# Will this change to a Trainium2 kernel pass its check?

The kernel runs 4 model parts in a row (deberta, vae, musicgen, opt350) on the 8 cores of one Trainium2 chip. It is written with Tile and Bass and kept as a source tree under src/, which a build step joins into one file. The check builds it, runs it in the instruction-level simulator with the race detector on, and compares the outputs with a reference. The source before the change passes.

## The change

~~~diff
--- a/src/common/arena.py
+++ b/src/common/arena.py
@@ -3,6 +3,7 @@
 BF, F32 = mybir.dt.bfloat16, mybir.dt.float32
 SIZE = 212_800
 SCRATCH = SIZE - 640
+SPARE = SIZE - 128
 BANK = 512
 PARTS = (0, 3, 6)
 class Psum:
@@ -17,7 +18,7 @@
         ends = (*PARTS[1:], 8)
         self.parts = [stack.enter_context(self.nc.psum_tensor(f"psum{a}", [128, (b - a) * BANK], F32)) for a, b in zip(PARTS, ends)]
         self.psum = Psum()
-        self.scratch = iter([self.place(f"scratch{i}", [1, 1], F32, SCRATCH + 32 * i) for i in range(20)])
+        self.scratch = iter([self.place(f"scratch{i}", [1, 1], F32, SCRATCH + 32 * i) for i in range(16)])
     def place(self, name, shape, dtype, offset):
         width = mybir.dt.size(dtype) if hasattr(mybir.dt, "size") else {BF: 2, F32: 4}[dtype]
         for n in shape[1:]:
--- a/src/common/params.py
+++ b/src/common/params.py
@@ -1,29 +1,32 @@
-from src.common.arena import BF, F32
+from src.common.arena import BF, F32, SPARE
 class Params:
-    def __init__(self, k, layer, vectors, offset, stream):
+    def __init__(self, k, layer, vectors, offset, stream, wide=()):
         self.k = k
         self.first, rows, pieces = {}, 0, []
-        for name, vec in vectors:
+        for name, vec in (v for v in vectors if v[0] not in wide):
             self.first[name] = rows
-            n = vec.shape[0]
-            full, part = divmod(n, 128)
-            if full:
-                pieces.append((slice(rows, rows + full), 128, vec[0:full * 128].rearrange("(a b) -> a b", b=128)))
-            if part:
-                pieces.append((slice(rows + full, rows + full + 1), part, vec[full * 128:n].unsqueeze(0)))
-            rows += full + (part > 0)
+            n = vec.shape[0] // 128
+            pieces.append((slice(rows, rows + n), vec.rearrange("(a b) -> a b", b=128)))
+            rows += n
         assert rows <= 128
-        self.rows = rows
-        self.raw = k.arena.place(f"{layer}_rows", [rows, 128], BF, offset)
-        self.cols = k.arena.place(f"{layer}_cols", [128, rows], F32, offset + 256)
-        if any(width < 128 for _, width, _ in pieces):
-            k.nc.vector.memset(self.raw[:], 0.0)
-        stream.load(self.raw, *((self.raw[at, 0:width], source) for at, width, source in pieces))
+        self.rows, self.wide = rows, len(wide) * 8
+        self.first |= {name: rows + 8 * i for i, name in enumerate(wide)}
+        self.cols = k.arena.place(f"{layer}_cols", [128, rows + self.wide], F32, offset + 256)
+        if rows:
+            self.raw = k.arena.place(f"{layer}_rows", [rows, 128], BF, offset)
+            stream.load(self.raw, *((self.raw[at, :], source) for at, source in pieces))
+        if wide:
+            self.raw_wide = k.arena.place(f"{layer}_wide", [128, len(wide), 8], BF, SPARE if rows else offset)
+            named = dict(vectors)
+            stream.load(self.raw_wide, *((self.raw_wide[:, i, :], named[name].rearrange("(p a) -> p a", a=8)) for i, name in enumerate(wide)))
     def turn(self, bank):
         k = self.k
-        ps = k.arena.bank_bf(bank)[:, 0:self.rows]
-        k.nc.tensor.transpose(ps, self.raw[:], k.consts.eye[0:self.rows, 0:self.rows])
-        k.nc.vector.tensor_copy(self.cols[:], ps)
+        if self.rows:
+            ps = k.arena.bank_bf(bank)[:, 0:self.rows]
+            k.nc.tensor.transpose(ps, self.raw[:], k.consts.eye[0:self.rows, 0:self.rows])
+            k.nc.vector.tensor_copy(self.cols[:, 0:self.rows], ps)
+        if self.wide:
+            k.nc.vector.tensor_copy(self.cols[:, self.rows:], self.raw_wide[:].rearrange("p n a -> p (n a)"))
     def col(self, name, i=0, p0=0, p1=128):
         c = self.first[name] + i
         return self.cols[p0:p1, c:c + 1]
--- a/src/common/rows.py
+++ b/src/common/rows.py
@@ -18,8 +18,6 @@
     dve.after(act, act.up(nc.scalar.activation(r, r, ACT.Exp, scale=-0.5)))
     free = then() if then else None
     centred = lambda x, xn: dve.up(nc.vector.tensor_scalar(xn, x, mean, r, ALU.subtract, ALU.mult))
-    if len(parts) == 1:
-        return [(dve, centred(*parts[0]))] * 2
     if then:
         first = centred(*parts[0])
         dve.after(*free)
@@ -27,16 +25,15 @@
     act.after(dve, dve.up(nc.vector.scalar_tensor_tensor(shift, mean, -1.0, r, ALU.mult, ALU.mult)))
     x, xn = parts[1]
     return [(dve, centred(*parts[0])), (act, act.up(nc.scalar.activation(xn, x, ACT.Identity, bias=shift, scale=r)))]
-def turn(k, s, xn, hT, gain, bias, ready, banks, same=False):
+def turn(k, s, xn, hT, gain, bias, ready, banks):
     nc, t, steps = k.nc, xn.shape[0], {}
     ranges = (range(SPLIT), range(SPLIT, 8))
     views = [k.arena.bank_bf(b)[:, 0:len(r) * t].rearrange("p (a t) -> p a t", t=t) for b, r in zip(banks, ranges)]
+    for step in ready:
+        s.pe.after(*step)
     for part, blocks in enumerate(ranges):
         for a in blocks:
-            if a in (0, 4):
-                s.pe.after(*ready[a // 4])
-            c = 128 * (a % 4 if same else a)
-            mm = nc.tensor.transpose(views[part][:, a - blocks[0], :], xn[:, c:c + 128], k.consts.eye[0:t, 0:t])
+            mm = nc.tensor.transpose(views[part][:, a - blocks[0], :], xn[:, a:1024:8], k.consts.eye[0:t, 0:t])
         s.pe.up(mm)
     for part, (e, blocks) in enumerate(zip((s.dve, s.act), ranges)):
         e.after(s.pe, s.pe.n - 1 + part)
--- a/src/common/stream.py
+++ b/src/common/stream.py
@@ -10,7 +10,6 @@
                 self.engine.dma_start(out=out, in_=in_).then_inc(sem, 16)
     def hold(self, tensor):
         self.engine.keepalive_nop([self.engine.lower_ap(tensor)])
-    def rows(self, tensor, source, first=0):
-        blocks = source.shape[0] // 128
-        self.load(tensor, (tensor[:, first:first + blocks, :], source.rearrange("(a p) c -> p a c", p=128)))
+    def rows(self, tensor, source, wide=False):
+        self.load(tensor, (tensor[:], source.rearrange("(p a) c -> p a c" if wide else "(a p) c -> p a c", p=128)))
 
--- a/src/musicgen/attention.py
+++ b/src/musicgen/attention.py
@@ -54,8 +54,8 @@
     banks = [k.arena.bank(n) for n in range(2)]
     parts = [(x, m.xn[:, 512 * n:512 * n + 512]) for n, x in enumerate(banks)]
     return turned(k, s, m, which, rows.normalize(k, s, list(zip(banks, ready)), parts, m.small, then, between))
-def turned(k, s, m, which, parts, same=False):
-    return rows.turn(k, s, m.xn, m.hT, k.mp.span("g_" + which, KB), k.mp.span("b_" + which, KB), parts, (2, 3), same)
+def turned(k, s, m, which, parts):
+    return rows.turn(k, s, m.xn, m.hT, k.mp.span("g_" + which, KB), k.mp.span("b_" + which, KB), parts, (2, 3))
 def finish(k, s, m, pe, dve, act):
     s.pe.last(m.xn, m.hT, k.consts.eye, k.arena.psum, *pe)
     s.dve.last(m.xn, m.hT, m.small, k.mp.cols, k.arena.psum, *dve)
@@ -66,13 +66,13 @@
         for n in range(2):
             nc.tensor.matmul(k.arena.bank(n), k.consts.eye[:], source[:], start=True, stop=True)
         keep_warm(k, 7, 6)
-        parts = rows.normalize(k, s, [(source[:], None)], [(source[:], m.xn[:, 0:512])], m.small)
-        ready = turned(k, s, m, "a", parts, same=True)
+        parts = rows.normalize(k, s, [(source[:], None)], [(source[:], m.xn[:, 512 * n:512 * n + 512]) for n in range(2)], m.small)
+        ready = turned(k, s, m, "a", parts)
         kept = list(project(k, s, m, ready, ((4, "q", m.qT, False), (5, "k", m.kT, False), (6, "v", m.v, True))))
         attend(k, s, m, m.kT, m.v, m.mix[0], True, kept)
         s.pe.last(source, m.xn, m.hT, k.consts.eye, k.arena.psum, m.w["q"], m.w["k"], m.w["v"], m.qT, m.kT, m.v, m.p, m.pT)
         s.dve.last(source, m.xn, m.hT, m.small, k.mp.cols, k.arena.psum, m.qT, m.v, m.s, m.p, m.pT, m.soft, k.consts.all32)
-        s.act.last(m.hT, m.small, k.mp.cols, k.consts.eps, k.arena.psum, m.kT, m.s, m.p, m.soft)
+        s.act.last(source, m.xn, m.hT, m.small, k.mp.cols, k.consts.eps, k.arena.psum, m.kT, m.s, m.p, m.soft)
 def to_memory(k, m):
     with k.sections.open("m_cross") as s:
         keep_warm(k, 7, 4)
--- a/src/musicgen/layer.py
+++ b/src/musicgen/layer.py
@@ -5,7 +5,7 @@
         if n == "mem":
             k.stream.load(m.mem, (m.mem[:], k.ins["musicgen_mem"][:, :]))
         else:
-            k.stream.rows(m.w[n], k.ins["musicgen_w_" + n][:, :])
+            k.stream.rows(m.w[n], k.ins["musicgen_w_" + n][:, :], n in ("q", "k", "v", "cq", "ck", "cv", "up"))
 def run(k, m, source, xT, homes, beside):
     with Exchange(k, [m.got[0][:], m.got[1][:], m.got_tail[:], m.got_rows[:], *(h[0] for h in homes)], 4 + len(homes)) as x:
         attention.to_itself(k, m, source)
--- a/src/musicgen/memory.py
+++ b/src/musicgen/memory.py
@@ -1,11 +1,11 @@
 from src.common.gemm import accumulate
-from src.musicgen.config import MB, T
+from src.musicgen.config import MB, MEM, T
 def keys_and_values(k, m):
     nc = k.nc
     with k.sections.open("m_memory") as s:
         ps = k.arena.bank_bf(4)[:, 0:MB * T].rearrange("p (a t) -> p a t", t=T)
         for a in range(MB):
-            mm = nc.tensor.transpose(ps[:, a, :], m.mem[:, 128 * a:128 * a + 128], k.consts.eye[:])
+            mm = nc.tensor.transpose(ps[:, a, :], m.mem[:, a:MEM:MB], k.consts.eye[:])
         s.dve.after(s.pe, s.pe.up(mm))
         s.pe.after(s.dve, s.dve.up(nc.vector.tensor_copy(m.memT[:], ps)))
         out = k.arena.bank(5)
--- a/src/musicgen/mlp.py
+++ b/src/musicgen/mlp.py
@@ -3,7 +3,7 @@
 from src.common.gemm import accumulate
 from src.common.warm import keep_warm
 from src.musicgen.attention import normed, project_out
-from src.musicgen.config import HB, KB, T, TAIL
+from src.musicgen.config import DIM, HB, KB, T, TAIL
 ALU, ACT = mybir.AluOpType, mybir.ActivationFunctionType
 def turned_tail(bank):
     return bank[:, 0:KB * TAIL].rearrange("p (a t) -> p a t", t=TAIL)
@@ -17,7 +17,7 @@
         def turn_tail(blocks):
             for a in blocks:
                 out = turned_tail(bank(5))[:, a, :]
-                mm = nc.tensor.matmul(out, m.x[:, 128 * a:128 * a + 128], k.consts.eye32[:, T - TAIL:T], start=a == 0, stop=False, skip_group_check=True)
+                mm = nc.tensor.matmul(out, m.x[:, a:DIM:KB], k.consts.eye32[:, T - TAIL:T], start=a == 0, stop=False, skip_group_check=True)
             return mm
         def first_half():
             act.after(dve)
@@ -42,7 +42,7 @@
         pe.after(act, act.up(nc.scalar.activation(m.hid[:], hidden, ACT.Gelu_apprx_tanh)))
         tail = turned_tail(bank(6))
         for a in range(KB):
-            mm = accumulate(nc, tail[:, a, :], [(m.w["down"][:, b, 128 * a:128 * a + 128], m.hid[:, b, T - TAIL:T]) for b in range(HB)])
+            mm = accumulate(nc, tail[:, a, :], [(m.w["down"][:, b, a:DIM:KB], m.hid[:, b, T - TAIL:T]) for b in range(HB)])
         dve.after(pe, pe.up(mm))
         dve.up(nc.vector.tensor_copy(m.tail[:], tail))
         dve.last(m.tail)
--- a/src/opt350/config.py
+++ b/src/opt350/config.py
@@ -2,6 +2,7 @@
 KB, HB = DIM // 128, HID // 128
 SCALE = 0.125
 VECTORS = ("b_q", "b_k", "b_v", "b_o", "g_a", "b_a", "b_up", "b_down", "g_m", "b_m")
+WIDE = ("b_o", "g_a", "b_a", "b_down", "g_m", "b_m")
 CORES = ("core_a", "core_b", "hbm")
 SPEC = {f"opt350_w_{n}": (None, CORES) for n in ("q", "k", "v", "up")}
 SPEC |= {f"opt350_b_{n}": (CORES,) for n in ("q", "k", "v", "up")}
--- a/src/opt350/layer.py
+++ b/src/opt350/layer.py
@@ -9,7 +9,7 @@
         elif n == "o":
             k.stream.load(o.w["o"], (o.w["o"][:], k.ins["opt350_w_o"][:, :]))
         else:
-            k.stream.rows(o.w[n], k.ins["opt350_w_" + n][:, :])
+            k.stream.rows(o.w[n], k.ins["opt350_w_" + n][:, :], n != "down")
 def run(k, o, prepare_ride, ride, store):
     flat = [part[:].rearrange("p a t -> p (a t)") for part in o.part]
     with Exchange(k, [o.got[0][:], o.got[1][:], ride[0]], 3) as x:
--- a/src/opt350/tail.py
+++ b/src/opt350/tail.py
@@ -3,7 +3,7 @@
 from src.common.norm import centre, deviation, normalize, square
 from src.common.warm import keep_warm
 from src.opt350 import attention
-from src.opt350.config import B, HB, KB
+from src.opt350.config import B, DIM, HB, KB
 ALU, ACT = mybir.AluOpType, mybir.ActivationFunctionType
 def block(a):
     return slice(128 * a, 128 * a + 128)
@@ -32,7 +32,7 @@
     with k.sections.open("o_mix") as s:
         attention.attend(k, s, o, attention.project(k, s, o))
         s.pe.after(s.dve)
-        parts(k, s, o, 0, lambda a: [(o.w["o"][:, block(a)], o.mix[:])], o.xT)
+        parts(k, s, o, 0, lambda a: [(o.w["o"][:, a:DIM:KB], o.mix[:])], o.xT)
         s.pe.last(*(o.w[n] for n in "qkvo"), o.xT, o.q_diag, o.kT, o.qk, o.ones, o.p16, o.new, o.v_past, o.pT, o.mix, k.consts.eye, k.consts.all32, k.arena.psum)
         s.act.last(o.p, o.small, o.pT, k.arena.psum)
         s.dve.last(o.q, o.k, o.v, o.q_two, o.qk, o.q_diag, o.small, o.p, o.p16, o.new, o.vnew, o.mix, o.xT, k.op.cols, k.consts.all32, k.arena.psum)
@@ -68,7 +68,7 @@
         dve.after(dve)
         dve.up(nc.vector.tensor_tensor(o.x1[:], o.work[:], wide(k.op.span("b_a", KB)), ALU.add))
         dve.after(dve)
-        parts(k, s, o, 1, lambda a: [(o.w["down"][:, b, block(a)], o.hid[:, b, :]) for b in range(HB)], o.x1)
+        parts(k, s, o, 1, lambda a: [(o.w["down"][:, b, a:DIM:KB], o.hid[:, b, :]) for b in range(HB)], o.x1)
         s.pe.last(o.w["up"], o.w["down"], o.x1b, o.hid, o.got[0], o.zb, o.sq, k.consts.eye, k.consts.ones, k.arena.psum)
         s.pool.last(o.x1b, k.op.cols)
         s.act.last(o.work, o.sq, o.stat, k.consts.eps, k.arena.psum)
@@ -89,7 +89,8 @@
                 mm = nc.tensor.transpose(ps[:, block(a)], o.x1b[:, 4 * half + a, 0:B], k.consts.eye[:])
             e.after(pe, pe.up(mm))
             copy = nc.scalar.copy if half == 0 else nc.vector.tensor_copy
-            e.up(copy(o.y[:, 512 * half:512 * half + 512], ps))
+            out = o.y[:].rearrange("t (p a) -> t a p", a=KB)[:, 4 * half:4 * half + 4, :]
+            e.up(copy(out, ps.rearrange("t (a p) -> t a p", a=4)))
         s.pe.last(o.x1b, o.got[1], o.zb, o.sq, k.consts.eye, k.consts.ones, k.arena.psum)
         s.act.last(o.work, o.sq, o.stat, o.y, k.consts.eps, k.arena.psum)
         s.dve.last(o.z, o.zb, o.work, o.stat, o.x1b, o.y, k.op.cols, k.arena.psum)
--- a/src/schedule.py
+++ b/src/schedule.py
@@ -19,7 +19,7 @@
 from src.musicgen.plan import Plan as MusicgenPlan
 from src.opt350 import attention as opt_attention
 from src.opt350 import layer as opt350
-from src.opt350.config import VECTORS as OPT_VECTORS
+from src.opt350.config import VECTORS as OPT_VECTORS, WIDE as OPT_WIDE
 from src.opt350.plan import Plan as OptPlan
 from src.vae import conv, edges, fuse
 from src.vae import layer as vae
@@ -38,15 +38,15 @@
     def read_index(self):
         self.rank_g = self.nc.gpsimd.partition_id()
         self.parity_g = self.rank_g % 2
-def params(k, stream, layer, prefix, names, slot):
-    vectors = [(n, k.ins[prefix + n] if n != "time" else k.ins[prefix + n][0, :]) for n in names]
-    return Params(k, layer, vectors, PARAMS + 512 * slot, stream)
+def params(k, stream, layer, prefix, names, slot, wide=()):
+    vectors = [(n, k.ins[prefix + n][:] if n != "time" else k.ins[prefix + n][0, :]) for n in names]
+    return Params(k, layer, vectors, PARAMS + 512 * slot, stream, wide)
 def early_loads(k, e):
     vae.load(k, e, "k")
     k.consts.load_rest(k.stream)
     k.vp = params(k, k.stream, "v", "vae_", VAE_VECTORS, 1)
-    k.mp = params(k, k.stream, "m", "musicgen_", MUSICGEN_VECTORS, 2)
-    k.op = params(k, k.stream, "o", "opt350_", OPT_VECTORS, 3)
+    k.mp = params(k, k.stream, "m", "musicgen_", MUSICGEN_VECTORS, 2, MUSICGEN_VECTORS)
+    k.op = params(k, k.stream, "o", "opt350_", OPT_VECTORS, 3, OPT_WIDE)
 def beside_vae(k, d, e, m, o):
     def first():
         fuse.first(k, e)
@@ -58,7 +58,7 @@
         turn_back.finish(k, d)
         fuse.second(k, e)
         k.stream.hold(e.norms[1].got[:])
-        musicgen.load(k, m, "o", "mem", "ck", "cv")
+        musicgen.load(k, m, "o")
     def third():
         k.stream.hold(e.got_x[:])
         musicgen.load(k, m, "co", "up")
@@ -96,7 +96,7 @@
         vae.load(k, e, "c1", "c2", "q", "v", "o")
         k.dp.turn(7)
         edges.load(k, e)
-        heads = lambda: musicgen.load(k, m, "q", "k", "v", "cq")
+        heads = lambda: musicgen.load(k, m, "q", "k", "v", "cq", "mem", "ck", "cv")
         deberta.feed_forward(k, d, heads, conv.tokens, e.norms[0].pay)
         vae.run(k, e, d.y0T, beside_vae(k, d, e, m, o))
         opt_attention.clear(k, o)
~~~

## Review

The diff moves the loads of mem, ck and cv from the second step beside the VAE into the heads callback handed to deberta.feed_forward, and it also gives the opt350 vectors a tile at SPARE. This look reads src/schedule.py around those hunks: at which point is the heads callback passed on, which loads share k.stream, and where do the turn calls of k.mp and k.op stand?

~~~text
$ cat -n src/schedule.py | sed -n '38,112p'
38	    def read_index(self):
39	        self.rank_g = self.nc.gpsimd.partition_id()
40	        self.parity_g = self.rank_g % 2
41	def params(k, stream, layer, prefix, names, slot):
42	    vectors = [(n, k.ins[prefix + n] if n != "time" else k.ins[prefix + n][0, :]) for n in names]
43	    return Params(k, layer, vectors, PARAMS + 512 * slot, stream)
44	def early_loads(k, e):
45	    vae.load(k, e, "k")
46	    k.consts.load_rest(k.stream)
47	    k.vp = params(k, k.stream, "v", "vae_", VAE_VECTORS, 1)
48	    k.mp = params(k, k.stream, "m", "musicgen_", MUSICGEN_VECTORS, 2)
49	    k.op = params(k, k.stream, "o", "opt350_", OPT_VECTORS, 3)
50	def beside_vae(k, d, e, m, o):
51	    def first():
52	        fuse.first(k, e)
53	        k.vp.turn(7)
54	        k.consts.cast()
55	        k.stream.hold(e.norms[0].got[:])
56	        opt350.load(k, o, "k_past", "v_past")
57	    def second():
58	        turn_back.finish(k, d)
59	        fuse.second(k, e)
60	        k.stream.hold(e.norms[1].got[:])
61	        musicgen.load(k, m, "o", "mem", "ck", "cv")
62	    def third():
63	        k.stream.hold(e.got_x[:])
64	        musicgen.load(k, m, "co", "up")
65	    return first, second, third
66	def beside_musicgen(k, d, m, o, only):
67	    def first():
68	        memory.keys_and_values(k, m)
69	        opt_attention.turn_keys(k, o, 0)
70	        k.stream.hold(m.got[0][:])
71	        musicgen.load(k, m, "down")
72	    def second():
73	        opt_attention.turn_keys(k, o, 1)
74	        k.stream.hold(m.got[1][:])
75	        deberta.store_output(k, d, only)
76	    def third():
77	        k.stream.hold(m.got_tail[:])
78	        opt350.load(k, o, "up", "down")
79	    return first, second, third
80	def last_stores(k, m, e, only):
81	    vae_output.store_output(k, e, only)
82	    musicgen_output.store(k, m)
83	def run(tc, ins, outs):
84	    with ExitStack() as stack:
85	        stack.enter_context(tc.manual_schedule())
86	        k = Kernel(tc, ins, outs, stack)
87	        nc = k.nc
88	        d, e, m, o = DebertaPlan(k.arena), VaePlan(k.arena), MusicgenPlan(k.arena), OptPlan(k.arena)
89	        k.read_index()
90	        k.consts.load_eye(k.start)
91	        deberta_load.first(k, d)
92	        keep_warm(k, 4, 7, k.consts.ones)
93	        tables.load(k, tables.LN_EXP)
94	        k.dp = params(k, k.side, "d", "deberta_", DEBERTA_VECTORS, 0)
95	        deberta.project_and_mix(k, d, lambda: early_loads(k, e))
96	        vae.load(k, e, "c1", "c2", "q", "v", "o")
97	        k.dp.turn(7)
98	        edges.load(k, e)
99	        heads = lambda: musicgen.load(k, m, "q", "k", "v", "cq")
100	        deberta.feed_forward(k, d, heads, conv.tokens, e.norms[0].pay)
101	        vae.run(k, e, d.y0T, beside_vae(k, d, e, m, o))
102	        opt_attention.clear(k, o)
103	        only = dict(cond=nc.sync.partition_id() == 0)
104	        turn_back.turn(k, d)
105	        k.mp.turn(7)
106	        k.op.turn(7)
107	        opt_attention.turn_keys(k, o, 2)
108	        k.stream.hold(e.rows[:])
109	        opt350.load(k, o, "q", "k", "v", "o")
110	        homes = [deberta.home(d), vae_output.home(e)]
111	        musicgen.run(k, m, e.rows, o.xT, homes, beside_musicgen(k, d, m, o, only))
112	        ride = m.y2[:], m.y2_mine[:], "R p c -> S (R p) c"
~~~

The lines show that heads goes to deberta.feed_forward at line 100, ahead of vae.run at line 101, whereas mem, ck and cv were loaded after the hold of e.norms[1].got at lines 60 and 61. From the loads at lines 61 and 99, this look asks where every tile is placed: at which offsets do mem, ck, cv, the Params tiles and their neighbours lie?

~~~text
$ grep -rnE 'place\(|place,|PARAMS|SCRATCH|SPARE|VECTORS =' src
src/opt350/config.py:4:VECTORS = ("b_q", "b_k", "b_v", "b_o", "g_a", "b_a", "b_up", "b_down", "g_m", "b_m")
src/opt350/plan.py:6:        at, o = arena.place, OPT_WEIGHTS
src/deberta/config.py:9:VECTORS = ("b_o", "g_a", "b_a", "b_down", "g_m", "b_m", "b_up")
src/musicgen/config.py:7:VECTORS = ("g_a", "b_a", "g_c", "b_c", "g_m", "b_m")
src/musicgen/plan.py:6:        at, o = arena.place, MUSICGEN_WEIGHTS
src/vae/config.py:7:VECTORS = ("g_r1", "b_r1", "b_c1c", "g_r2", "b_r2", "b_c2c", "g_at", "b_at", "b_q", "b_k", "b_v", "b_o", "time")
src/vae/plan.py:14:        at, o = arena.place, VAE_WEIGHTS
src/vae/steps.py:6:def place(k, banks, m):
src/vae/steps.py:9:    return k.nc.tensor.matmul(place(k, banks, m), lhsT, rhs, start=first and m % 2 == 0, stop=last, skip_group_check=True)
src/vae/steps.py:21:        ps, a, b = view(place(k, banks, m)), scale[:, m:m + 1], bias[:, m:m + 1]
src/schedule.py:5:from src.common.map import PARAMS
src/schedule.py:43:    return Params(k, layer, vectors, PARAMS + 512 * slot, stream)
src/common/params.py:17:        self.raw = k.arena.place(f"{layer}_rows", [rows, 128], BF, offset)
src/common/params.py:18:        self.cols = k.arena.place(f"{layer}_cols", [128, rows], F32, offset + 256)
src/common/arena.py:5:SCRATCH = SIZE - 640
src/common/arena.py:20:        self.scratch = iter([self.place(f"scratch{i}", [1, 1], F32, SCRATCH + 32 * i) for i in range(20)])
src/common/arena.py:21:    def place(self, name, shape, dtype, offset):
src/common/consts.py:23:        self.eye32 = arena.place("eye32", [128, 128], F32, offset)
src/common/consts.py:24:        self.eye = arena.place("eye", [128, 128], BF, offset + 512)
src/common/consts.py:25:        self.ones = arena.place("ones", [128, 128], BF, offset + 768)
src/common/consts.py:26:        self.eps = arena.place("eps", [128, 1], F32, offset + 1024)
src/common/consts.py:27:        self.all32 = arena.place("tables32", [128, total], F32, offset + 1056)
src/common/consts.py:29:        self.all = arena.place("tables", [128, total], BF, low)
src/common/map.py:1:PARAMS = 5_376
src/build.py:20:    return SRC.parent / (module.replace(".", "/") + ".py")
src/build.py:47:        self.prefix = "" if name == "src.main" else name.removeprefix("src.").replace(".", "_") + "__"
src/build.py:181:    def place(name):
src/build.py:186:                place(x)
src/build.py:191:            place(name)
src/build.py:195:        where.append((len(out), name.replace(".", "/") + ".py"))
~~~

The printed lines give the entry points src/musicgen/plan.py:6 and src/vae/plan.py:14 but hide the offsets behind a short alias, so the place of mem, ck and cv is not shown yet. From src/musicgen/plan.py:6 and src/vae/plan.py:14, this look asks at which offsets the tiles of all plans lie, who draws on the iterator k.arena.scratch now cut to 16, and what src/common/map.py holds.

~~~text
$ grep -rnE '\bat\("|\bat\(f"|scratch|^MUSICGEN_|^VAE_|^OPT_|^[A-Z_]+ = [0-9_]+$|_WEIGHTS|= at\(' src
src/opt350/plan.py:2:from src.common.map import OPT_DOWN, OPT_TURNED, OPT_WEIGHTS, OPT_WORK
src/opt350/plan.py:6:        at, o = arena.place, OPT_WEIGHTS
src/opt350/plan.py:7:        self.w = {n: at(f"o_w_{n}", [128, KB, 128], BF, o + 2_048 * i) for i, n in enumerate("qkv")}
src/opt350/plan.py:8:        self.w["o"] = at("o_w_o", [128, DIM], BF, o + 6_144)
src/opt350/plan.py:9:        self.w["up"] = at("o_w_up", [128, KB, HID], BF, o + 8_192)
src/opt350/plan.py:10:        self.w["down"] = at("o_w_down", [128, HB, DIM], BF, OPT_DOWN)
src/opt350/plan.py:11:        self.k_past = at("o_k_past", [128, B // 2, 2, 128], BF, o + 24_576)
src/opt350/plan.py:12:        self.v_past = at("o_v_past", [128, B // 2, 2, 128], BF, o + 30_720)
src/opt350/plan.py:13:        self.kT = at("o_kT", [128, B // 2, 2, 128], BF, OPT_TURNED)
src/opt350/plan.py:15:        self.xT = at("o_xT", [128, KB, B], BF, o)
src/opt350/plan.py:16:        self.q = at("o_q", [128, B], F32, o + 384)
src/opt350/plan.py:17:        self.k = at("o_k", [128, B], F32, o + 480)
src/opt350/plan.py:18:        self.v = at("o_v", [128, B], F32, o + 576)
src/opt350/plan.py:19:        self.q_two = at("o_q_two", [128, B, 2], F32, o + 672)
src/opt350/plan.py:20:        self.qk = at("o_qk", [128, B, 2], F32, o + 864)
src/opt350/plan.py:21:        self.q_diag = at("o_q_diag", [128, B, 2 * B], BF, o + 1_056)
src/opt350/plan.py:23:        self.p = at("o_p", [2 * B, PAST + 1], F32, o)
src/opt350/plan.py:24:        self.p16 = at("o_p16", [2 * B, PAST], BF, o + 544)
src/opt350/plan.py:25:        self.pT = at("o_pT", [128, 2, 2 * B], BF, o + 1_216 + 6_912)
src/opt350/plan.py:26:        self.new = at("o_new", [2 * B, B], F32, o + 896)
src/opt350/plan.py:27:        self.small = at("o_small", [128, 4], F32, o + 992)
src/opt350/plan.py:28:        self.ones = at("o_ones", [128, 1], F32, o + 1_024)
src/opt350/plan.py:29:        self.vnew = at("o_vnew", [128, B], F32, o + 1_056)
src/opt350/plan.py:30:        self.mix = at("o_mix", [128, B], BF, o + 1_152)
src/opt350/plan.py:31:        self.part = [at(f"o_part{i}", [128, KB, B], BF, o + 1_216 + 384 * i) for i in range(2)]
src/opt350/plan.py:32:        self.got = [at(f"o_got{i}", [128, 8, KB * B], BF, o + 1_984 + 3_072 * i) for i in range(2)]
src/opt350/plan.py:34:        self.z = at("o_z", [128, KB, B], F32, o)
src/opt350/plan.py:35:        self.work = at("o_work", [128, KB, B], F32, o + 768)
src/opt350/plan.py:36:        self.x1 = at("o_x1", [128, KB, B], F32, o + 1_536)
src/opt350/plan.py:37:        self.sq = at("o_sq", [128, KB, B], BF, o + 2_304)
src/opt350/plan.py:38:        self.zb = at("o_zb", [128, KB, B], BF, OPT_WORK + 2_400)
src/opt350/plan.py:39:        self.x1b = at("o_x1b", [128, KB, B + 1], BF, o + 2_688)
src/opt350/plan.py:40:        self.stat = at("o_stat", [128, B], F32, o + 3_104)
src/opt350/plan.py:41:        self.t = at("o_t", [128, HB, B], F32, OPT_WORK + 1_056)
src/opt350/plan.py:42:        self.bias = at("o_bias", [128, HB], F32, OPT_WORK + 1_440)
src/opt350/plan.py:43:        self.hid = at("o_hid", [128, HB, B], BF, o + 3_264)
src/opt350/plan.py:44:        self.y = at("o_y", [B, DIM], BF, OPT_WORK)
src/deberta/config.py:5:MINE = 160
src/deberta/config.py:6:HALF = 80
src/deberta/config.py:7:QUERIES = 640
(170 lines in all)
~~~

The result gave the opt350 offsets only and was cut at 40 of 170 lines; the users of scratch and the offsets of mem, ck and cv were not shown. src/musicgen/plan.py:6 takes MUSICGEN_WEIGHTS as its base, so this look reads that plan: at which offsets do m.mem, m.w[ck] and m.w[cv] lie, and what sizes do they have?

~~~text
$ cat -n src/musicgen/plan.py | sed -n '1,60p'
1	from src.common.arena import BF, F32
2	from src.common.map import MUSICGEN_DOWN, MUSICGEN_WEIGHTS, MUSICGEN_WORK
3	from src.musicgen.config import DIM, HB, HID, KB, MB, MEM, T, TAIL
4	class Plan:
5	    def __init__(self, arena):
6	        at, o = arena.place, MUSICGEN_WEIGHTS
7	        self.w = {n: at(f"m_w_{n}", [128, KB, 128], BF, o + 2_048 * i) for i, n in enumerate(("q", "k", "v", "cq"))}
8	        o += 8_192
9	        self.w |= {n: at(f"m_w_{n}", [128, MB, 128], BF, o + 1_536 * i) for i, n in enumerate(("ck", "cv"))}
10	        o += 3_072
11	        self.w |= {n: at(f"m_w_{n}", [128, KB, DIM], BF, o + 16_384 * i) for i, n in enumerate(("o", "co"))}
12	        o += 32_768
13	        self.w["up"] = at("m_w_up", [128, KB, HID], BF, o)
14	        self.mem = at("m_mem", [128, MEM], BF, o + 8_192)
15	        self.memT = at("m_memT", [128, MB, T], BF, o + 9_728)
16	        self.ckT = at("m_ckT", [128, T], BF, o + 11_264)
17	        self.cv = at("m_cv", [128, 128], BF, o + 11_520)
18	        self.w["down"] = at("m_w_down", [128, HB, DIM], BF, MUSICGEN_DOWN)
19	        o = MUSICGEN_WORK
20	        self.x = at("m_x", [T, DIM], F32, o)
21	        self.xn = at("m_xn", [T, DIM], BF, o + 4_096)
22	        self.hT = at("m_hT", [128, KB, T], BF, o + 6_144)
23	        o += 8_192
24	        self.qT = at("m_qT", [128, T], BF, o)
25	        self.kT = at("m_kT", [128, T], BF, o + 256)
26	        self.v = at("m_v", [128, 128], BF, o + 512)
27	        self.s = at("m_s", [T, 2, T], F32, o + 768)
28	        self.p = at("m_p", [T, 2, T], BF, o + 1_792)
29	        self.pT = at("m_pT", [T, 2, T], BF, o + 2_304)
30	        self.mix = [at(f"m_mix{i}", [128, T], BF, o + 2_816 + 256 * i) for i in range(2)]
31	        self.got = [at(f"m_got{i}", [128, 8, T], BF, o + 3_328 + 2_048 * i) for i in range(2)]
32	        self.small = at("m_small", [128, 24], F32, o + 7_424)
33	        self.soft = at("m_soft", [128, 4, 2], F32, o + 7_520)
34	        o += 7_552
35	        self.hid = at("m_hid", [128, HB, T], BF, o)
36	        self.part = at("m_part", [T, DIM], BF, o + 1_024)
37	        self.tail = at("m_tail", [128, KB, TAIL], BF, o + 3_072)
38	        self.got_tail = at("m_got_tail", [128, 8, KB * TAIL], BF, o + 3_456)
39	        o += 7_296
40	        self.got_rows = at("m_got_rows", [128, DIM], BF, o)
41	        self.y2_mine = at("m_y2_mine", [16, DIM], BF, MUSICGEN_WORK + 6_144)
42	        self.y2 = at("m_y2", [128, DIM], BF, MUSICGEN_WORK + 4_096)
~~~

The opt350 plan lines at src/opt350/plan.py:2 import their bases from src.common.map, and src/schedule.py:5 takes PARAMS from there. This look reads src/common/map.py: which bytes do the weight regions of VAE, musicgen, opt350 and deberta cover, and which of them overlap?

~~~text
$ cat -n src/common/map.py | sed -n '1,40p'
1	PARAMS = 5_376
2	EDGES = 7_424
3	VAE_WEIGHTS = 7_936
4	MUSICGEN_WORK = VAE_WEIGHTS
5	OPT_WORK = 33_408
6	DEBERTA_UP = VAE_WEIGHTS + 40_960
7	OPT_WEIGHTS = DEBERTA_UP
8	MUSICGEN_DOWN = OPT_WEIGHTS + 16_384
9	DEBERTA_DOWN = DEBERTA_UP + 36_864
10	VAE_WORK = DEBERTA_DOWN
11	DEBERTA_TOKENS = DEBERTA_DOWN + 36_864
12	OPT_DOWN = DEBERTA_TOKENS
13	OPT_TURNED = DEBERTA_TOKENS + 8_192
14	HOME_1 = DEBERTA_TOKENS + 18_432
15	DEBERTA_HEADS = DEBERTA_TOKENS + 30_720
16	MUSICGEN_WEIGHTS = DEBERTA_HEADS
~~~

The line src/vae/plan.py:14 takes VAE_WEIGHTS as its base, and vae.run at src/schedule.py:101 now runs after the issue of the loads of mem, ck and cv. This look reads src/vae/plan.py: which VAE tiles lie in which bytes, so that they can be set against the musicgen tiles?

~~~text
$ cat -n src/vae/plan.py | sed -n '1,60p'
1	from src.common.arena import BF, F32
2	from src.common.map import DEBERTA_TOKENS, EDGES, HOME_1, MUSICGEN_WEIGHTS, VAE_WEIGHTS, VAE_WORK
3	from src.vae.config import DIM, KB, MINE, PAY, RUN
4	class Norm:
5	    def __init__(self, at, n, o):
6	        self.pay = at(f"v_pay{n}", [128, PAY], F32, o)
7	        self.got = at(f"v_got{n}", [128, 8, PAY], F32, o + 128)
8	        self.mean = at(f"v_mean{n}", [128, 2, KB], F32, o + 928)
9	        self.t = at(f"v_t{n}", [128, 3, KB], F32, o + 960)
10	        self.a = at(f"v_a{n}", [128, KB], F32, o + 1_024)
11	        self.b = at(f"v_b{n}", [128, KB], F32, o + 1_056)
12	class Plan:
13	    def __init__(self, arena):
14	        at, o = arena.place, VAE_WEIGHTS
15	        self.w_c = [at(f"v_w_c{i}", [128, 3, KB, DIM], BF, o + 12_288 * i) for i in range(2)]
16	        o += 24_576
17	        self.w = {n: at(f"v_w_{n}", [128, KB, DIM], BF, o + 4_096 * i) for i, n in enumerate("qkvo")}
18	        t = DEBERTA_TOKENS
19	        self.wT = {n: at(f"v_w_{n}T", [128, KB, DIM], BF, MUSICGEN_WEIGHTS + 27_648 + 4_096 * i) for i, n in enumerate("qkv")}
20	        self.w_qk = at("v_w_qk", [128, KB, DIM], BF, t + 18_432)
21	        self.w_vo = at("v_w_vo", [128, KB, DIM], BF, t + 25_600)
22	        self.k_bias = at("v_k_bias", [128, KB], F32, t + 29_696)
23	        self.o_bias = at("v_o_bias", [128, KB], F32, t + 29_728)
24	        self.b16 = at("v_b16", [128, 2 * KB], BF, t + 29_760)
25	        o = VAE_WORK
26	        self.got_x = at("v_got_x", [128, 8, KB, MINE], BF, o)
27	        self.xr = at("v_xr", [128, 8, DIM], BF, o + 8_192)
28	        o += 16_384
29	        self.norms = [Norm(at, n, o + 1_088 * n) for n in range(3)]
30	        o += 3_264
31	        self.h = at("v_h", [128, KB, 2, RUN + 2], BF, o)
32	        self.y = at("v_y", [128, KB, MINE], F32, o + 1_056)
33	        self.x1 = at("v_x1", [128, KB, MINE], F32, o + 3_104)
34	        o += 5_152
35	        self.ends = at("v_ends", [128, KB, 4], F32, o + 2_048)
36	        self.valid = at("v_valid", [128, 4], F32, EDGES)
37	        self.b_time = at("v_b_time", [128, KB], F32, o + 2_144)
38	        self.top = at("v_top", [128, 4], F32, o + 2_176)
39	        self.h3 = at("v_h3", [128, KB, MINE], BF, o + 1_024)
40	        o += 2_208
41	        self.x1b = at("v_x1b", [128, KB, MINE], BF, o)
42	        self.qk = at("v_qk", [128, KB, MINE], BF, o + 1_024)
43	        self.junk = at("v_junk", [128, 2, KB, MINE], BF, o + 2_048)
44	        self.p = at("v_p", [128, 8 * MINE], BF, o + 2_048)
45	        self.pT = at("v_pT", [128, 8, MINE], BF, o + 4_096)
46	        self.x1c = at("v_x1c", [128, KB, MINE], F32, o + 6_144)
47	        self.y1 = at("v_y1", [128, DIM], BF, o + 6_144)
48	        self.rows = at("v_rows", [128, DIM], BF, o + 8_192)
49	        self.home = at("v_home", [MINE, 8, DIM], BF, HOME_1)
~~~

These lines place m.mem at MUSICGEN_WEIGHTS + 52,224, ck at + 8,192 and cv at + 9,728, and m.x on v_w_c0 from 7,936. Open hazards: bytes under DEBERTA_HEADS, the scratch count, channel order, and turn_tail, whose columns a:DIM:KB now cross both halves of m.x. From the hunk of src/musicgen/mlp.py: which write of m.x stands before each turn_tail, and which wait?

~~~text
$ cat -n src/musicgen/mlp.py | sed -n '1,62p'
1	from concourse import mybir
2	from src.common import tables
3	from src.common.gemm import accumulate
4	from src.common.warm import keep_warm
5	from src.musicgen.attention import normed, project_out
6	from src.musicgen.config import HB, KB, T, TAIL
7	ALU, ACT = mybir.AluOpType, mybir.ActivationFunctionType
8	def turned_tail(bank):
9	    return bank[:, 0:KB * TAIL].rearrange("p (a t) -> p a t", t=TAIL)
10	def expand(k, m):
11	    nc, bank = k.nc, k.arena.bank
12	    with k.sections.open("m_mlp") as s:
13	        pe, act, dve = s.pe, s.act, s.dve
14	        keep_warm(k, 7, 12)
15	        steps = project_out(k, s, m.got[1], m.w["co"], 4)
16	        kept = lambda n: act.up(nc.scalar.copy(m.x[:, 512 * n:512 * n + 512], bank(n)))
17	        def turn_tail(blocks):
18	            for a in blocks:
19	                out = turned_tail(bank(5))[:, a, :]
20	                mm = nc.tensor.matmul(out, m.x[:, 128 * a:128 * a + 128], k.consts.eye32[:, T - TAIL:T], start=a == 0, stop=False, skip_group_check=True)
21	            return mm
22	        def first_half():
23	            act.after(dve)
24	            pe.after(act, kept(0))
25	            turn_tail(range(4))
26	            keep_warm(k, 7, 4)
27	        def beside():
28	            copied.append((act, kept(1)))
29	            tables.load(k, tables.GELU)
30	            return copied[0]
31	        copied = []
32	        ready = normed(k, s, m, "m", steps, beside, first_half)
33	        hidden = bank(4).rearrange("p (b t) -> p b t", t=T)
34	        for a in range(KB):
35	            pe.after(*ready[a])
36	            for b in range(HB):
37	                w = m.w["up"][:, a, 128 * b:128 * b + 128]
38	                mm = nc.tensor.matmul(hidden[:, b, :], w, m.hT[:, a, :], start=a + b == 0, stop=a == KB - 1, skip_group_check=True)
39	        act.after(pe, pe.up(mm))
40	        pe.after(*copied[0])
41	        turn_tail(range(4, 8))
42	        pe.after(act, act.up(nc.scalar.activation(m.hid[:], hidden, ACT.Gelu_apprx_tanh)))
43	        tail = turned_tail(bank(6))
44	        for a in range(KB):
45	            mm = accumulate(nc, tail[:, a, :], [(m.w["down"][:, b, 128 * a:128 * a + 128], m.hid[:, b, T - TAIL:T]) for b in range(HB)])
46	        dve.after(pe, pe.up(mm))
47	        dve.up(nc.vector.tensor_copy(m.tail[:], tail))
48	        dve.last(m.tail)
49	        dve.seal(k.arena)
50	        tables.load(k, tables.LN_EXP)
51	        s.pe.last(m.x, m.xn, m.hT, m.hid, m.got[1], m.w["co"], m.w["up"], m.w["down"], k.consts.eye, k.consts.eye32, k.arena.psum)
52	        s.dve.last(m.xn, m.hT, m.small, k.mp.cols, k.arena.psum)
53	        s.act.last(m.x, m.hT, m.small, m.hid, k.mp.cols, k.consts.eps, k.arena.psum)
54	def contract(k, m):
55	    nc = k.nc
56	    with k.sections.open("m_parts") as s:
57	        for n in range(2):
58	            cols = slice(512 * n, 512 * n + 512)
59	            ps = k.arena.bank(2 + n)
60	            s.dve.after(s.pe, s.pe.up(accumulate(nc, ps, [(m.hid[:, b, :], m.w["down"][:, b, cols]) for b in range(HB)])))
61	            s.dve.up(nc.vector.scalar_tensor_tensor(m.part[:, cols], m.x[:, cols], 0.125, ps, ALU.mult, ALU.add))
62	        s.pe.last(m.hid, m.w["down"], k.arena.psum)
~~~

Line 24 waits for kept(0), columns 0 to 511 of m.x, and line 25 turns blocks 0 to 3, which the change spreads over columns up to 1,019; kept(1) stands in beside at line 28. From normed at line 32: where are then and between called, who else writes or reads m.x, and who draws on arena.scratch?

~~~text
$ grep -rnE 'scratch|\bm\.x[],[]|between|\bthen\b|m\.mem\b|"ck"|DEBERTA_HEADS|def seal|def last' src
src/musicgen/config.py:9:SPEC = {f"musicgen_w_{n}": (None, CORES) for n in ("q", "k", "v", "cq", "ck", "cv", "up")} | {"musicgen_w_down": (CORES, None)}
src/musicgen/layer.py:6:            k.stream.load(m.mem, (m.mem[:], k.ins["musicgen_mem"][:, :]))
src/musicgen/mlp.py:16:        kept = lambda n: act.up(nc.scalar.copy(m.x[:, 512 * n:512 * n + 512], bank(n)))
src/musicgen/mlp.py:20:                mm = nc.tensor.matmul(out, m.x[:, 128 * a:128 * a + 128], k.consts.eye32[:, T - TAIL:T], start=a == 0, stop=False, skip_group_check=True)
src/musicgen/mlp.py:51:        s.pe.last(m.x, m.xn, m.hT, m.hid, m.got[1], m.w["co"], m.w["up"], m.w["down"], k.consts.eye, k.consts.eye32, k.arena.psum)
src/musicgen/mlp.py:53:        s.act.last(m.x, m.hT, m.small, m.hid, k.mp.cols, k.consts.eps, k.arena.psum)
src/musicgen/mlp.py:61:            s.dve.up(nc.vector.scalar_tensor_tensor(m.part[:, cols], m.x[:, cols], 0.125, ps, ALU.mult, ALU.add))
src/musicgen/mlp.py:63:        s.dve.last(m.x, m.part, k.arena.psum)
src/musicgen/plan.py:9:        self.w |= {n: at(f"m_w_{n}", [128, MB, 128], BF, o + 1_536 * i) for i, n in enumerate(("ck", "cv"))}
src/musicgen/memory.py:8:            mm = nc.tensor.transpose(ps[:, a, :], m.mem[:, 128 * a:128 * a + 128], k.consts.eye[:])
src/musicgen/memory.py:12:        accumulate(nc, out[:, 0:T], [(m.w["ck"][:, a, :], m.memT[:, a, :]) for a in range(MB)])
src/musicgen/memory.py:16:        s.pe.last(m.mem, m.memT, m.w["ck"], m.w["cv"], k.consts.eye, k.arena.psum)
src/musicgen/attention.py:53:def normed(k, s, m, which, ready, then=None, between=None):
src/musicgen/attention.py:56:    return turned(k, s, m, which, rows.normalize(k, s, list(zip(banks, ready)), parts, m.small, then, between))
src/schedule.py:61:        musicgen.load(k, m, "o", "mem", "ck", "cv")
src/schedule.py:80:def last_stores(k, m, e, only):
src/common/section.py:13:    def last(self, *tensors):
src/common/section.py:17:    def seal(self, arena, *tensors):
src/common/section.py:18:        word = next(arena.scratch)
src/common/arena.py:20:        self.scratch = iter([self.place(f"scratch{i}", [1, 1], F32, SCRATCH + 32 * i) for i in range(20)])
src/common/rows.py:4:def normalize(k, s, sources, parts, small, then=None, between=None):
src/common/rows.py:10:        if between and i == 0:
src/common/rows.py:11:            between()
src/common/rows.py:19:    free = then() if then else None
src/common/rows.py:23:    if then:
src/common/map.py:15:DEBERTA_HEADS = DEBERTA_TOKENS + 30_720
src/common/map.py:16:MUSICGEN_WEIGHTS = DEBERTA_HEADS
~~~

Lines 10, 11 and 19 of src/common/rows.py call between at source 0 and then later, so turn_tail(range(4)) precedes kept(1). Scratch is drawn at src/common/section.py:18; the callers were not shown. The result of reading unwritten m.x columns now decides: where in lib/concourse do a race, an unwritten read and a read of another tensor's bytes get reported?

~~~text
$ grep -rnE '(raise|Error|assert|def ).*([Rr]ace|[Uu]ninit|[Uu]nwritten|[Ss]tale|never written|before.*writ|[Pp]oison)|race_detector|uninitialized' lib/concourse
(library or docs, not printed)
~~~

The grep pointed to lib/concourse/race_detector.pyi:54 and :141 for race errors, and to lib/concourse/timeline_sim.py:176, where a check of uninitialized reads defaults to true; it did not show which one speaks first. This look searches docs for how a read of bytes last written through another tensor, here v_w_c0 under m.x, is judged.

~~~text
$ grep -rnE '[Uu]ninitiali|unwritten|never been written|no longer (hold|own)|another (tensor|tile)'"'"'s|[Ss]tale|RaceCondition|before (it|they|anything) (is|are|has been|have been|was|were)? ?written' docs
(library or docs, not printed)
~~~

The docs lines pointed to pages on engines, DMA and PSUM and did not say how a read of earlier bytes of another tensor is judged; that stays open. From src/common/section.py:18 and from DEBERTA_HEADS, which equals MUSICGEN_WEIGHTS, this look asks two things: how many seal calls stand in src against 16 scratch words, and which deberta tiles lie near m.mem, ck and cv?

~~~text
$ grep -rnE '\.seal\(|\bat\(f?"d_|arena\.SCRATCH|t = DEBERTA|o = DEBERTA' src
src/opt350/tail.py:17:    s.dve.seal(k.arena)
src/deberta/plan.py:7:        self.w_up = [at(f"d_w_up{i}", [128, KB, 768], BF, DEBERTA_UP + 9_216 * i) for i in range(4)]
src/deberta/plan.py:8:        self.w_down = [at(f"d_w_down{i}", [128, 6, KB * 128], BF, DEBERTA_DOWN + 9_216 * i) for i in range(4)]
src/deberta/plan.py:9:        o = DEBERTA_TOKENS
src/deberta/plan.py:10:        self.xT = at("d_xT", [128, KB, QUERIES], BF, o)
src/deberta/plan.py:11:        self.k_own = [at(f"d_k_own{i}", [128, 128 * n], BF, o + 7_680 + 1_024 * i) for i, n in enumerate((4, 1))]
src/deberta/plan.py:12:        self.k2_own = [at("d_k2_own0", [128, 256], BF, o + 8_960), at("d_k2_own1", [64, 128], BF, o + 9_472)]
src/deberta/plan.py:13:        self.v_own = at("d_v_own", [128, 5, 192], BF, o + 9_728)
src/deberta/plan.py:14:        self.x_own = at("d_x_own", [HALF, 2, KB * 128], BF, o + 11_648)
src/deberta/plan.py:15:        self.x = [at(f"d_x{i}", [128, KB * 128], BF, o + 15_360 + 1_536 * i) for i in range(5)]
src/deberta/plan.py:16:        self.s = [at(f"d_s{i}", [128, TOKENS], F32, o + 15_360 + 5_120 * i) for i in range(2)]
src/deberta/plan.py:17:        self.p = [at(f"d_p{i}", [128, TOKENS], BF, o + 25_600 + 2_560 * i) for i in range(2)]
src/deberta/plan.py:19:        self.w_qkv = [at(f"d_w_{n}", [128, KB, 192], BF, o + 2_304 * i) for i, n in enumerate("qkv")]
src/deberta/plan.py:21:        self.kT = [at(f"d_kT{i}", [128, TOKENS], BF, o + 2_560 * i) for i in range(2)]
src/deberta/plan.py:23:        self.qT = [at(f"d_qT{i}", [128, QUERIES], BF, o + 1_280 * i) for i in range(2)]
src/deberta/plan.py:24:        self.v = at("d_v", [128, TOKENS // 128, 192], BF, o + 2_560)
src/deberta/plan.py:25:        self.mix = at("d_mix", [128, 5, 192], BF, o + 6_400)
src/deberta/plan.py:27:        self.win = [at(f"d_win{h}", [128, WINDOW], BF, o + 4_608 * h) for h in range(3)]
src/deberta/plan.py:29:        self.pT = [at(f"d_pT{i}", [128, 10, 128], BF, o + 2_560 * i) for i in range(2)]
src/deberta/plan.py:31:        self.mixA = at("d_mixA", [128, 8, HALF], BF, o)
src/deberta/plan.py:32:        self.mixB = at("d_mixB", [128, 8, HALF], BF, o + 1_280)
src/deberta/plan.py:33:        self.gotA = at("d_gotA", [128, 8, HALF], BF, o + 2_560)
src/deberta/plan.py:34:        self.gotB = at("d_gotB", [128, 8, HALF], BF, o + 3_840)
src/deberta/plan.py:36:        self.small = at("d_small", [128, 15, 4], F32, o)
src/deberta/plan.py:37:        self.b_rows = at("d_b_rows", [3, 192], BF, o + 256)
src/deberta/plan.py:38:        self.b = at("d_b", [128, 6], F32, o + 640)
src/deberta/plan.py:40:        self.w_oA = at("d_w_oA", [128, 4, KB * 128], BF, o)
src/deberta/plan.py:41:        self.w_oB = at("d_w_oB", [128, 2, KB * 128], BF, o + 6_144)
src/deberta/plan.py:43:        self.xoT = at("d_xoT", [128, KB, MINE], BF, o)
src/deberta/plan.py:45:        o = DEBERTA_TOKENS
src/deberta/plan.py:46:        self.z = at("d_z", [128, KB, MINE], F32, o)
src/deberta/plan.py:47:        self.work = at("d_work", [128, KB, MINE], F32, o + 3_840)
src/deberta/plan.py:48:        self.x1 = at("d_x1", [128, KB, MINE], F32, o + 7_680)
src/deberta/plan.py:49:        self.x1b = at("d_x1b", [128, KB, MINE + 1], BF, o + 12_160)
src/deberta/plan.py:50:        self.bias = at("d_bias", [128, HB], F32, o + 14_112)
src/deberta/plan.py:52:        self.sq = at("d_sq", [128, KB, MINE], BF, o + 10_240)
src/deberta/plan.py:53:        self.zb = at("d_zb", [128, KB, MINE], BF, o + 12_160)
src/deberta/plan.py:54:        self.hid = [at(f"d_hid{g}", [128, 3, MINE], BF, o + 960 * g) for g in range(HB // 3)]
src/deberta/plan.py:55:        self.stat = at("d_stat", [128, MINE], F32, DEBERTA_TOKENS + 11_520)
src/deberta/plan.py:56:        self.y0T = at("d_y0T", [128, 4, MINE], BF, o + 8_320)
(56 lines in all)
~~~

One seal line appears, src/opt350/tail.py:17, but 16 of 56 lines are cut, so the scratch count stays open; the printed deberta tiles lie from the bases DEBERTA_UP, DEBERTA_DOWN and DEBERTA_TOKENS, and the later bases under m.mem were hidden. The earlier grep pointed to lib/concourse/race_detector.pyi:54 and :141. This look asks how the detector classes a read of unwritten m.x columns and a later unordered write.

~~~text
$ cat -n lib/concourse/race_detector.pyi | sed -n '1,80p'
(library or docs, not printed)
~~~

The stub lists RaceCondition, SemaphoreRace and PsumBankConflict at lines 41 to 44, and does not show how a read of old bytes is classed. m.x shares its base 7,936 with v_w_c0, and turn_tail reads columns that kept(1) has not yet copied. The check is to show whether that early read, or the later unordered write, stops the kernel.

## Verdict

1. The change deals channels as 8p + a, so turn_tail in src/musicgen/mlp.py reads m.x[:, a:DIM:KB] instead of 128 adjacent columns.
2. Before, turn_tail(range(4)) read columns 0 to 511. Line 16 copies that half on ACT as kept(0), and line 24 makes PE wait for it. Blocks 4 to 7 waited at line 40 for kept(1).
3. Now block 0 alone reads 0, 8, ..., 1,016, half of them in columns 512 to 1,023. Line 24 still waits for kept(0) alone. first_half is between, called at src/common/rows.py:10-11 for source 0; kept(1) is in beside, called as then at line 19. PE therefore reads the second half ahead of its copy.
4. m.x starts at MUSICGEN_WORK = VAE_WEIGHTS = 7,936 (map.py:3-4; musicgen/plan.py:20), where v_w_c0 spans 12,288 bytes (vae/plan.py:14-15). The bytes at 9,984 to 12,031 likely still hold VAE weights. The later ACT write also lacks a printed wait on that PE read, so a data race is the second candidate; the read comes first.
5. SPARE: 16 words of 32 bytes end at SIZE - 128, and the wide tile needs 6 * 8 * 2 = 96 bytes. The number of seals is open.
6. mem, ck and cv miss v_w_qT to v_w_vT (27,648 to 39,936 from MUSICGEN_WEIGHTS); their release from deberta tiles stays open, weighed lower.
7. Weights, memT, down and o.y use matching channel orders in the diff.

Forecast: bad read.

## The check

~~~text
tile_stack_deberta_vae_musicgen_opt350.py: 49 modules, 2232 lines
E   concourse.bass_interp.WorkerFailure: Worker process crashed during simulation: 1 (exit code 1), 2 (exit code 1), 3 (exit code 1), 4 (exit code 1), 5 (exit code 1), 6 (exit code 1), 7 (exit code 1), 8 (exit code 1)
E   Worker 1 raised RuntimeError: Attempt to read data for sbuf tensor timed_kernel/m_x_251 (id: 162) accessed memory that's potentially conflicting with
E     - timed_kernel/v_w_c0_186 (debug: Some(OpDebugInfo(OpDebugInfoData { op_name: None, tensorizer_id: None, filename: Some("tile_stack_deberta_vae_musicgen_opt350.py"), lineno: Some(70), bass_funcname: Some("common_arena__Arena.place"), kernel_name: Some("test_tile_stack_deberta_vae_musicgen_opt350:timed_kernel"), 
E    [len(self.mem_ids) = 231]
E   caused by RuntimeError: in instruction I-6174: OpDebugInfo(OpDebugInfoData { op_name: None, tensorizer_id: None, filename: Some("tile_stack_deberta_vae_musicgen_opt350.py"), lineno: Some(1366), bass_funcname: Some("musicgen_mlp__expand.<locals>.turn_tail"), kernel_name: Some("test_tile_stack_deberta_vae_musicgen_opt350:timed_kernel"), 
E   (The other workers' errors are in this exception's `raised`, and on stderr.)
1 failed
~~~

## Finding the cause

The check answered with a bad read: turn_tail reads m_x bytes that v_w_c0 wrote last, in instruction I-6174. From src/musicgen/mlp.py:22-32 this look reads the body of normalize in src/common/rows.py: where do between and then stand against the engine waits?

~~~text
$ cat -n src/common/rows.py | sed -n '1,50p'
1	from concourse import mybir
2	ALU, ACT = mybir.AluOpType, mybir.ActivationFunctionType
3	SPLIT = 5
4	def normalize(k, s, sources, parts, small, then=None, between=None):
5	    nc, dve, act = k.nc, s.dve, s.act
6	    for i, (ap, step) in enumerate(sources):
7	        if step:
8	            dve.after(*step)
9	        dve.up(nc.vector.bn_stats(small[:, 6 * i:6 * i + 6], ap))
10	        if between and i == 0:
11	            between()
12	    mean, var, r, shift = (small[:, i:i + 1] for i in (12, 13, 14, 15))
13	    dve.after(dve)
14	    dve.up(nc.vector.bn_aggr(small[:, 12:14], small[:, 0:6 * len(sources)]))
15	    act.after(dve)
16	    act.up(nc.scalar.activation(r, var, ACT.Ln, bias=k.consts.eps[0:var.shape[0], :]))
17	    act.after(act)
18	    dve.after(act, act.up(nc.scalar.activation(r, r, ACT.Exp, scale=-0.5)))
19	    free = then() if then else None
20	    centred = lambda x, xn: dve.up(nc.vector.tensor_scalar(xn, x, mean, r, ALU.subtract, ALU.mult))
21	    if then:
22	        first = centred(*parts[0])
23	        dve.after(*free)
24	        return [(dve, first), (dve, centred(*parts[1]))]
25	    act.after(dve, dve.up(nc.vector.scalar_tensor_tensor(shift, mean, -1.0, r, ALU.mult, ALU.mult)))
26	    x, xn = parts[1]
27	    return [(dve, centred(*parts[0])), (act, act.up(nc.scalar.activation(xn, x, ACT.Identity, bias=shift, scale=r)))]
28	def turn(k, s, xn, hT, gain, bias, ready, banks):
29	    nc, t, steps = k.nc, xn.shape[0], {}
30	    ranges = (range(SPLIT), range(SPLIT, 8))
31	    views = [k.arena.bank_bf(b)[:, 0:len(r) * t].rearrange("p (a t) -> p a t", t=t) for b, r in zip(banks, ranges)]
32	    for step in ready:
33	        s.pe.after(*step)
34	    for part, blocks in enumerate(ranges):
35	        for a in blocks:
36	            mm = nc.tensor.transpose(views[part][:, a - blocks[0], :], xn[:, a:1024:8], k.consts.eye[0:t, 0:t])
37	        s.pe.up(mm)
38	    for part, (e, blocks) in enumerate(zip((s.dve, s.act), ranges)):
39	        e.after(s.pe, s.pe.n - 1 + part)
40	        for a in blocks:
41	            ps, g, b = views[part][:, a - blocks[0], :], gain[:, a:a + 1], bias[:, a:a + 1]
42	            if part:
43	                e.up(nc.scalar.activation(hT[:, a, :], ps, ACT.Identity, bias=b, scale=g))
44	            else:
45	                e.up(nc.vector.tensor_scalar(hT[:, a, :], ps, g, b, ALU.mult, ALU.add))
46	            steps[a] = e, e.n
47	    return [steps[a] for a in range(8)]
~~~

The check named m_x_251 read against v_w_c0_186 from turn_tail. From pe.after, up and seal in src/musicgen/mlp.py:13-49, this look reads src/common/section.py: what do after, up and last emit, and does a wait for kept(1) on ACT also cover kept(0)?

~~~text
$ cat -n src/common/section.py | sed -n '1,70p'
1	from src.common.arena import Psum
2	ENGINES = ("tensor", "scalar", "vector", "gpsimd", "sync")
3	class Steps:
4	    def __init__(self, engine, sem, done):
5	        self.engine, self.sem, self.done, self.n = engine, sem, done, 0
6	    def up(self, inst, by=1):
7	        inst.then_inc(self.sem, by)
8	        self.n += by
9	        return self.n
10	    def after(self, other, n=None):
11	        if n != 0:
12	            self.engine.wait_ge(other.sem, other.n if n is None else n)
13	    def last(self, *tensors):
14	        assert self.n, "nothing counted yet"
15	        whole = lambda t: t if isinstance(t, Psum) or hasattr(t, "space") and hasattr(t, "ap") and not hasattr(t, "alloc_name") else t[:]
16	        self.done.setdefault((self.sem, self.n), []).extend(map(whole, tensors))
17	    def seal(self, arena, *tensors):
18	        word = next(arena.scratch)
19	        self.up(self.engine.memset(word[:], 0.0))
20	        self.last(word, *tensors)
21	class Sections:
22	    def __init__(self, tc, nc, psum, sets=2):
23	        self.tc, self.nc, self.psum, self.turn = tc, nc, psum, 0
24	        self.sets = [{e: tc.alloc_semaphore(f"step_{e}_{i}") for e in ENGINES[:4]} for i in range(sets)]
25	        self.dma = {}
26	    def open(self, name, dma=()):
27	        sems = self.sets[self.turn % len(self.sets)]
28	        self.turn += 1
29	        for d in dma:
30	            if d not in self.dma:
31	                self.dma[d] = self.tc.alloc_semaphore(f"dma_{d}")
32	        return Section(self, name, sems, {d: self.dma[d] for d in dma})
33	class Section:
34	    def __init__(self, owner, name, sems, dma):
35	        self.done, self.psum = {}, owner.psum
36	        self.guard = owner.tc.tile_critical(name=name, done=self.done)
37	        nc = owner.nc
38	        self.pe, self.act, self.dve, self.pool = (Steps(getattr(nc, e), sems[e], self.done) for e in ENGINES[:4])
39	        self.dma = {d: Steps(nc.sync, sem, self.done) for d, sem in dma.items()}
40	    def __enter__(self):
41	        self.guard.__enter__()
42	        self.psum.touched.clear()
43	        return self
44	    def __exit__(self, *error):
45	        parts = [t[:] for t in self.psum.touched]
46	        for listed in self.done.values():
47	            listed[:] = [x for t in listed for x in (parts if isinstance(t, Psum) else [t])]
48	        return self.guard.__exit__(*error)
~~~

The message named one PE instruction of turn_tail and m_x. From turned_tail(bank(5)) at src/musicgen/mlp.py:19, this look asks who else uses bank 5 or turned_tail and when, since a move of the first four blocks moves their start flag as well.

~~~text
$ grep -rnE 'turned_tail|turn_tail|bank\(5\)|bank_bf\(5\)|keep_warm\(k, 5' src
src/opt350/attention.py:62:    ps = k.arena.bank_bf(5)[:, 0:4 * B].rearrange("p (l c) -> p l c", l=2)
src/deberta/ffn.py:78:        keep_warm(k, 5, 6)
src/deberta/ffn.py:80:        dve.after(*deviation(k, s, d.sq, d.stat[:], 7, PARTS, squared, lambda: keep_warm(k, 5, 14)))
src/musicgen/output.py:3:from src.musicgen.mlp import turned_tail
src/musicgen/output.py:8:        ps = k.arena.bank(5)[:, 0:KB * TAIL]
src/musicgen/output.py:12:        s.dve.up(nc.vector.tensor_copy(xT[:], turned_tail(k.arena.bank(5))))
src/musicgen/mlp.py:8:def turned_tail(bank):
src/musicgen/mlp.py:17:        def turn_tail(blocks):
src/musicgen/mlp.py:19:                out = turned_tail(bank(5))[:, a, :]
src/musicgen/mlp.py:25:            turn_tail(range(4))
src/musicgen/mlp.py:41:        turn_tail(range(4, 8))
src/musicgen/mlp.py:43:        tail = turned_tail(bank(6))
src/musicgen/memory.py:11:        out = k.arena.bank(5)
~~~

Steps.after at section.py:10-12 waits for a count, so the later ACT count of kept(1) stands behind kept(0). At rows.py:10-11 and 19 between precedes then. The bank 5 grep shows no other use inside m_mlp, so all eight blocks can start there after kept(1). The patch moves blocks 0 to 3 there; does the check then pass?

The message names turn_tail (I-6174) reading m_x bytes last written through v_w_c0. At src/musicgen/mlp.py:24-25 first_half makes PE wait for kept(0), the ACT copy of columns 0 to 511, and then turns blocks 0 to 3. The changed line 20 slices m.x[:, a:DIM:KB], so block 0 already takes columns up to 1,016. Columns 512 to 1,023 are copied by kept(1) at line 28, inside beside. src/common/rows.py calls between, which is first_half, at lines 10-11, and then, which is beside, at line 19. The second half therefore still holds VAE weights when PE reads it. The strided slice of the change set this off; the wait at line 40 for copied[0] guards blocks 4 to 7 and comes too late for the first four.

~~~diff
--- a/src/musicgen/mlp.py
+++ b/src/musicgen/mlp.py
@@ -21,8 +21,7 @@
             return mm
         def first_half():
             act.after(dve)
-            pe.after(act, kept(0))
-            turn_tail(range(4))
+            kept(0)
             keep_warm(k, 7, 4)
         def beside():
             copied.append((act, kept(1)))
@@ -38,7 +37,7 @@
                 mm = nc.tensor.matmul(hidden[:, b, :], w, m.hT[:, a, :], start=a + b == 0, stop=a == KB - 1, skip_group_check=True)
         act.after(pe, pe.up(mm))
         pe.after(*copied[0])
-        turn_tail(range(4, 8))
+        turn_tail(range(KB))
         pe.after(act, act.up(nc.scalar.activation(m.hid[:], hidden, ACT.Gelu_apprx_tanh)))
         tail = turned_tail(bank(6))
         for a in range(KB):
~~~

The check should pass: all eight blocks of turn_tail now run after the wait for kept(1), whose ACT count also covers kept(0), so PE reads m.x columns written through m_x. The start flag stays on block 0, and the strided layout of the change stays as it is. Likely the remaining layers agree with the reference.

~~~text
tile_stack_deberta_vae_musicgen_opt350.py: 49 modules, 2231 lines
Relative error of output 0 in the simulator: 2.824e-03
Relative error of output 1 in the simulator: 3.828e-03
Relative error of output 2 in the simulator: 4.705e-03
Relative error of output 3 in the simulator: 8.277e-03
1 passed
~~~

The fix was run again with one part left out at a time (lines of the changed kernel):
- src/musicgen/mlp.py:24: needed; without it: E   concourse.bass_interp.WorkerFailure: Worker process crashed during simulation: 1 (exit code 1), 2 (exit code 1), 3 (exit code 1), 4 (exit code 1), 5 (exit code 1), 6 (exit code 1), 7 (exit code 1)
- src/musicgen/mlp.py:41: needed; without it: E   AssertionError: relative error 9.067145e-01 > 2e-2 in output 3

## Why

In src/musicgen/mlp.py the change turns blocks from m.x[:, a:DIM:KB], so even block 0 takes columns of both halves. In first_half, which normalize calls as between, the PE wait ahead of turn_tail(range(4)) covers kept(0), the ACT copy of columns 0 to 511; kept(1), which copies the rest, is issued later, in beside. m.x starts where v_w_c0 starts, at 7,936, and the failing run names turn_tail reading m_x against v_w_c0. That message prints no columns; the half follows from the source. With all eight blocks behind the wait for copied[0], the check passed. The runs do not isolate whether the later ACT write would also race.

To carry away: blocks 0 to 3 passed where the PE wait ahead of them covered the ACT copies of all columns they read, and failed where it covered half.

Read before the verdict: src/schedule.py:38-112, src/musicgen/plan.py:1-60, src/common/map.py:1-40, src/vae/plan.py:1-60, src/musicgen/mlp.py:1-62, lib/concourse/race_detector.pyi:1-80.
